# Will this change to a Trainium2 kernel pass its check?

The kernel runs 3 model parts in a row (sana, mpt1b, qwenmoe) on the 8 cores of one Trainium2 chip. It is written with Tile and Bass and kept as a source tree under src/, which a build step joins into one file. The check builds it, runs it in the instruction-level simulator with the race detector on, and compares the outputs with a reference. The source before the change passes.

## The change

~~~diff
--- a/src/common/late_mean.py
+++ b/src/common/late_mean.py
@@ -29,6 +29,20 @@
             done = kn.nc.tensor.matmul(ps[:, b * P : b * P + w], lhsT=one, rhs=kn.const.ident[0:w, 0:w], start=part == 0, stop=part == parts - 1)
     kn.evac.copy(out, ps[:], engine)
     return done
+class Filler:
+    def __init__(self, kn, jobs):
+        self.kn, self.todo, self.ps = kn, [(job, k) for job in jobs for k in range(len(job[2]))], None
+    def run(self, n=None):
+        kn, now = self.kn, self.todo[:n]
+        self.todo = self.todo[len(now) :]
+        for (out, vec, rows, weights), k in now:
+            if k == 0:
+                self.ps = kn.psum("aux", list(out.shape), F32)
+            v, last = vec[0 : rows[k], k : k + 1].to_broadcast([rows[k], P]), k == len(rows) - 1
+            one = kn.nc.tensor.matmul(self.ps[:], lhsT=v, rhs=weights[k][0 : rows[k]], start=k == 0, stop=last)
+            if last:
+                kn.evac.copy(out, self.ps[:], "act")
+        return one
 def scaled(kn, out, x, shift, gain):
     kn.nc.vector.scalar_tensor_tensor(out=out, in0=x, scalar=shift, in1=gain, op0=ALU.subtract, op1=ALU.mult)
 def moments(kn, name, key, s, eps, shift):
--- a/src/mpt1b/qkv.py
+++ b/src/mpt1b/qkv.py
@@ -31,12 +31,12 @@
         for i, (out, by) in enumerate(outs):
             kn.evac.scale(out, t[:, i * COLS : (i + 1) * COLS], by, "act")
     return qk
-def sums(kn, n):
-    weights = [kn["mpt1b_v"][k] if n == "v" else kn["mpt1b_qk"][k][:, "qk".index(n), :] for k in range(KT)]
-    return late_mean.sums(kn, kn["m_g_a_col"], [P] * KT, weights)
-def spread_sums(kn, n, columns):
-    out = kn.kept.get("qkv_g") or kn.keep("qkv_g", [P, 3, COLS], F32)
-    kn.kept["event", "m_sums", n] = late_mean.spread(kn, out[:, "qkv".index(n), :], columns, 0, "act")
+def sums(kn):
+    out, jobs, vec = kn.keep("qkv_g", [P, 3, COLS], F32), [], kn["m_g_a_col"][:, 0, :]
+    for i, n in enumerate("qkv"):
+        weights = [kn["mpt1b_v"][k] if n == "v" else kn["mpt1b_qk"][k][:, i, :] for k in range(KT)]
+        jobs.append((out[:, i, :], vec, [P] * KT, weights))
+    return late_mean.Filler(kn, jobs)
 def turn_qk(kn, s, qk):
     ps = transpose.blocks(kn, qk, 4)
     qt = kn.keep("m_qt", [P, HEADS, P], BF16, slot=s)
--- a/src/sana/up.py
+++ b/src/sana/up.py
@@ -15,14 +15,11 @@
         parts.append([(P, 0, main), (96, 16, tail)])
     return [late_mean.column_loads(kn, "gb_m_col", parts)]
 def sums(kn):
-    vec = kn["gb_m_col"]
-    for v in range(2):
-        kn.nc.vector.memset(vec[96:97, v, 17:18], float(v))
-    return late_mean.sums(kn, vec, [P] * 16 + [96, 97], [kn["sana_wup"][k] for k in range(18)])
-def spread_sums(kn, columns):
+    vec, jobs, weights = kn["gb_m_col"], [], [kn["sana_wup"][k] for k in range(18)]
+    kn.nc.vector.memset(vec[96:97, 1, 17:18], 1.0)
     for v, of in enumerate("gb"):
-        out = kn.keep(f"up_{of}", [P, COLS], F32)
-        kn.kept["event", "up_sums", of] = late_mean.spread(kn, out[:], columns, v, "act")
+        jobs.append((kn.keep(f"up_{of}", [P, COLS], F32)[:], vec[:, v, :], [P] * 16 + [96, 96 + v], weights))
+    return late_mean.Filler(kn, jobs)
 def shift(kn, s):
     return kn["ln1_mv"][:, s, 0:1]
 def scaled(kn, s):
--- a/src/schedule.py
+++ b/src/schedule.py
@@ -69,37 +69,29 @@
     kn.stream.load(weights[:2])
     kn.stream.hold("q", 3)
     kn.stream.load(weights[2:])
-    h = None
+    sums = up.sums(kn)
     for s in range(3):
         oproj.project_out(kn, s)
-        if s:
-            up.send_normal(kn, s - 1, h)
-        else:
+        h = up.scaled(kn, s)
+        if s == 0:
             last = mix.turn_mix(kn, mixes[3], "mix3")
-        h = up.scaled(kn, s)
+        sums.run(7)
+        up.send_normal(kn, s, h)
         oproj.send_stats(kn, s)
-    columns = up.sums(kn)
-    up.send_normal(kn, 2, h)
-    up.spread_sums(kn, columns)
-    for s in range(3):
-        hidden = up.up(kn, s)
-        if s:
-            up.send_hidden(kn, s - 1, h)
-        h = hidden
-    columns = {"q": mpt_qkv.sums(kn, "q")}
-    up.send_hidden(kn, 2, h)
-    columns["k"] = mpt_qkv.sums(kn, "k")
+    sums.run()
+    sums = mpt_qkv.sums(kn)
+    for s in range(3):
+        h = up.up(kn, s)
+        sums.run(10)
+        up.send_hidden(kn, s, h)
     for s in range(3):
         down.down(kn, s)
-        if s:
-            norms.send_first(kn, s - 1, h)
         h = norms.first(kn, s)
+        sums.run(5)
+        norms.send_first(kn, s, h)
         down.send_stats(kn, s)
-    columns["v"] = mpt_qkv.sums(kn, "v")
-    norms.send_first(kn, 2, h)
+    kn.kept["event", "m_sums"] = sums.run()
     down.send_rows(kn, (0,))
-    for n, c in columns.items():
-        mpt_qkv.spread_sums(kn, n, c)
     return last
 def mpt1b(kn, last):
     mpt_qkv.prepare(kn)
@@ -107,7 +99,7 @@
     qk, ps, pts = {}, {}, {}
     def turn_qk(s):
         mpt_qkv.turn_qk(kn, s, qk[s])
-    kn.stream.hold("m_sums", "v")
+    kn.stream.hold("m_sums")
     kn.stream.load(mpt_loads.output(kn) + mpt_loads.up(kn), limit=4096)
     accs = mpt_qkv.begin(kn, 0)
     mpt_qkv.moments(kn, 0)
~~~

## Review

The change adds a Filler class to src/common/late_mean.py, and src/sana/up.py and src/mpt1b/qkv.py use it in place of late_mean.sums and late_mean.spread. What does the present src/common/late_mean.py do with column sums, PSUM tiles, weights and the returned instruction?

~~~text
$ cat -n src/common/late_mean.py | sed -n '1,70p'
1	from src.common import norm
2	from src.common.base import ALU, BF16, F32, P
3	def column_loads(kn, name, vectors):
4	    kts = max(first + src.shape[1] for parts in vectors for _, first, src in parts)
5	    t = kn.keep(name, [P, len(vectors), kts], BF16)
6	    return t, [(t[0:rows, v, first : first + src.shape[1]], src) for v, parts in enumerate(vectors) for rows, first, src in parts]
7	def sums(kn, vec, rows, weights):
8	    width, last = weights[0].shape[-1], len(rows) - 1
9	    blocks = [(b, min(P, width - b * P)) for b in range(-(-width // P))]
10	    shape = [P, len(blocks), vec.shape[1]]
11	    ps, out = kn.psum("aux", shape, F32), kn.tile("sum_cols", [P, 2, *shape[1:]], BF16)
12	    for b, w in blocks:
13	        for k, n in enumerate(rows):
14	            at = slice(b * P, b * P + w)
15	            kn.nc.tensor.matmul(ps[0:w, b, :], lhsT=weights[k][0:n, at], rhs=vec[0:n, :, k], start=k == 0, stop=k == last)
16	    full = width // P
17	    for w, at in ((P, slice(0, full)), (width % P, slice(full, full + 1))):
18	        if w:
19	            high, low, exact = out[0:w, 0, at, :], out[0:w, 1, at, :], ps[0:w, at, :]
20	            kn.nc.vector.tensor_copy(out=high, in_=exact)
21	            kn.nc.vector.tensor_tensor(out=low, in0=exact, in1=high, op=ALU.subtract)
22	    return out, blocks
23	def spread(kn, out, columns, vector, engine, parts=2):
24	    cols, blocks = columns
25	    ps = kn.psum("aux", list(out.shape), F32)
26	    for b, w in blocks:
27	        for part in range(parts):
28	            one = cols[0:w, part, b, vector : vector + 1].to_broadcast([w, P])
29	            done = kn.nc.tensor.matmul(ps[:, b * P : b * P + w], lhsT=one, rhs=kn.const.ident[0:w, 0:w], start=part == 0, stop=part == parts - 1)
30	    kn.evac.copy(out, ps[:], engine)
31	    return done
32	def scaled(kn, out, x, shift, gain):
33	    kn.nc.vector.scalar_tensor_tensor(out=out, in0=x, scalar=shift, in1=gain, op0=ALU.subtract, op1=ALU.mult)
34	def moments(kn, name, key, s, eps, shift):
35	    mv, r = kn.keep(name, [P, 2], F32, slot=(key, s)), kn.keep("m_rstd", [P, 1], F32, slot=(key, s))
36	    norm.gathered_into(kn, mv[:], (key, s))
37	    norm.rstd(kn, r[:], mv[:, 1:2], eps)
38	    rest = mv[:, 1:2]
39	    kn.nc.vector.tensor_tensor(out=rest, in0=mv[:, 0:1], in1=shift, op=ALU.subtract)
40	    return rest, r[:]
41	def without_mean(kn, out, acc, mean, sums):
42	    return kn.nc.vector.scalar_tensor_tensor(out=out, in0=sums, scalar=mean, in1=acc, op0=ALU.mult, op1=ALU.subtract, reverse1=True)
~~~

The old sums hold one short aux tile per call and leave bfloat16 columns; spread fills a second one. Filler keeps one aux tile open across calls. What does src/schedule.py place between those calls?

~~~text
$ cat -n src/schedule.py | sed -n '1,80p'
1	from concourse import mybir
2	from src.common import arms, vectors
3	from src.common.base import F32, P
4	from src.common.consts import Constants
5	from src.common.rows import OwnRows
6	from src.mpt1b import attend, norms, out
7	from src.mpt1b import loads as mpt_loads
8	from src.mpt1b import mlp as mpt_mlp
9	from src.mpt1b import oproj as mpt_oproj
10	from src.mpt1b import qkv as mpt_qkv
11	from src.qwenmoe import attend as q_attend
12	from src.qwenmoe import keys
13	from src.qwenmoe import loads as q_loads
14	from src.qwenmoe import norm as q_norm
15	from src.qwenmoe import oproj as q_oproj
16	from src.qwenmoe import qkv as q_qkv
17	from src.sana import down, ln1, loads, mix, oproj, qkv, state, up
18	def head(kn):
19	    load = kn.stream.load
20	    load([ln1.load(kn, 0), ln1.load(kn, 1), ln1.vector_loads(kn)], kn.nc.scalar)
21	    kv = loads.heads(kn, "kv", (0, 4, 8, 12, 17))
22	    load([*kv[0:4], ln1.load(kn, 2), *kv[4:6], ln1.load(kn, 3), *kv[6:]])
23	    load(loads.heads(kn, "q", (0, 8, 17)))
24	    kn.const = Constants(kn)
25	    ln1.prepare(kn)
26	    rows = OwnRows(kn, [oproj.bias_row(kn), up.gain_row(kn), *norms.gain_rows(kn)])
27	    kn.keep("keep_last", [P, 1], F32)
28	    for rank in arms.ranks(kn, mybir.EngineType.Pool):
29	        mix.prepare(kn, rank)
30	        rows.load(rank)
31	    ln1.moments(kn, 0)
32	    ln1.on_act(kn, 1, 0)
33	    vectors.turn(kn, "ln1_vec", kn["vec_rows"])
34	    xs = [ln1.normal(kn, 0)]
35	    ln1.on_act(kn, 1, 1)
36	    xs.append(ln1.normal(kn, 1))
37	    ln1.bias_rows(kn)
38	    qkv.prepare(kn)
39	    later = []
40	    def more(s):
41	        ln1.moments(kn, s)
42	        later.append(ln1.normal(kn, s))
43	    qkv.keys_values(kn, (0, 1), xs, True, [lambda: more(2), lambda: more(3)])
44	    load(loads.output(kn))
45	    load(loads.up(kn))
46	    load(loads.down(kn))
47	    kn.stream.small(up.vector_loads(kn) + norms.gain_loads(kn) + attend.slope_loads(kn))
48	    for prepare in (state.prepare, down.prepare, keys.prepare, attend.prepare, kn.const.attention):
49	        prepare(kn)
50	    qkv.keys_values(kn, (2, 3), later)
51	    return rows
52	def sana(kn, rows):
53	    mixes = {}
54	    qkv.prepare_rows(kn)
55	    qs = {0: qkv.queries(kn, 0)}
56	    state.collect(kn)
57	    kn.const.sequences(kn)
58	    rows.spread(range(0, 2))
59	    oproj.residual(kn)
60	    for s in range(1, 4):
61	        qs[s] = qkv.queries(kn, s)
62	        if s > 1:
63	            mix.send_mix(kn, s - 2, mix.turn_mix(kn, mixes[s - 2]))
64	        rows.spread(range(s + 1, s + 2))
65	        mixes[s - 1] = mix.mix(kn, s - 1, qkv.turn_queries(kn, qs[s - 1]))
66	    mix.send_mix(kn, 2, mix.turn_mix(kn, mixes[2]))
67	    mixes[3] = mix.mix(kn, 3, qkv.turn_queries(kn, qs[3]))
68	    weights = mpt_loads.qkv(kn)
69	    kn.stream.load(weights[:2])
70	    kn.stream.hold("q", 3)
71	    kn.stream.load(weights[2:])
72	    h = None
73	    for s in range(3):
74	        oproj.project_out(kn, s)
75	        if s:
76	            up.send_normal(kn, s - 1, h)
77	        else:
78	            last = mix.turn_mix(kn, mixes[3], "mix3")
79	        h = up.scaled(kn, s)
80	        oproj.send_stats(kn, s)
~~~

What does the rest of src/schedule.py do after the sums, and which holds on m_sums does it make?

~~~text
$ cat -n src/schedule.py | sed -n '80,158p'
80	        oproj.send_stats(kn, s)
81	    columns = up.sums(kn)
82	    up.send_normal(kn, 2, h)
83	    up.spread_sums(kn, columns)
84	    for s in range(3):
85	        hidden = up.up(kn, s)
86	        if s:
87	            up.send_hidden(kn, s - 1, h)
88	        h = hidden
89	    columns = {"q": mpt_qkv.sums(kn, "q")}
90	    up.send_hidden(kn, 2, h)
91	    columns["k"] = mpt_qkv.sums(kn, "k")
92	    for s in range(3):
93	        down.down(kn, s)
94	        if s:
95	            norms.send_first(kn, s - 1, h)
96	        h = norms.first(kn, s)
97	        down.send_stats(kn, s)
98	    columns["v"] = mpt_qkv.sums(kn, "v")
99	    norms.send_first(kn, 2, h)
100	    down.send_rows(kn, (0,))
101	    for n, c in columns.items():
102	        mpt_qkv.spread_sums(kn, n, c)
103	    return last
104	def mpt1b(kn, last):
105	    mpt_qkv.prepare(kn)
106	    mpt_oproj.prepare(kn)
107	    qk, ps, pts = {}, {}, {}
108	    def turn_qk(s):
109	        mpt_qkv.turn_qk(kn, s, qk[s])
110	    kn.stream.hold("m_sums", "v")
111	    kn.stream.load(mpt_loads.output(kn) + mpt_loads.up(kn), limit=4096)
112	    accs = mpt_qkv.begin(kn, 0)
113	    mpt_qkv.moments(kn, 0)
114	    qk[0] = mpt_qkv.finish(kn, 0, accs)
115	    attend.slope_rows(kn)
116	    mpt_qkv.moments(kn, 1)
117	    accs = mpt_qkv.begin(kn, 1, lambda: turn_qk(0))
118	    ps[0] = attend.scores(kn, 0)
119	    qk[1] = mpt_qkv.finish(kn, 1, accs)
120	    mpt_qkv.moments(kn, 2)
121	    pts[0] = attend.turn(kn, 0, ps[0])
122	    accs = mpt_qkv.begin(kn, 2, lambda: turn_qk(1))
123	    attend.send_mix(kn, 0, pts[0])
124	    early, late = mpt_loads.down(kn)
125	    kn.stream.hold("m_mix", 0)
126	    kn.stream.load(early[:2], limit=2048)
127	    ps[1] = attend.scores(kn, 1)
128	    qk[2] = mpt_qkv.finish(kn, 2, accs)
129	    pts[1] = attend.turn(kn, 1, ps[1])
130	    attend.send_mix(kn, 1, pts[1])
131	    mix.send_mix(kn, 3, last)
132	    turn_qk(2)
133	    ps[2] = attend.scores(kn, 2)
134	    columns = [mpt_mlp.sums(kn, i) for i in range(2)]
135	    attend.send_mix(kn, 2, attend.turn(kn, 2, ps[2]))
136	    kn.ex.settle(1)
137	    mpt_oproj.project(kn, 0)
138	    h = norms.second(kn, 0)
139	    mpt_oproj.send_stats(kn, 0)
140	    for i, c in enumerate(columns):
141	        mpt_mlp.spread_sums(kn, i, c)
142	    norms.send_second(kn, 0, h)
143	    mpt_oproj.project(kn, 1)
144	    h = norms.second(kn, 1)
145	    mpt_oproj.send_stats(kn, 1)
146	    oproj.project_out(kn, 3)
147	    normal = up.scaled(kn, 3)
148	    oproj.send_stats(kn, 3)
149	    norms.send_second(kn, 1, h)
150	    up.send_normal(kn, 3, normal)
151	    hs = {0: mpt_mlp.up(kn, 0)}
152	    kn.stream.hold("m_up", 0)
153	    kn.stream.load(early[2:] + late[:2], limit=2048)
154	    mpt_oproj.project(kn, 2)
155	    h = norms.second(kn, 2)
156	    mpt_oproj.send_stats(kn, 2)
157	    hidden = up.up(kn, 3)
158	    norms.send_second(kn, 2, h)
~~~

The schedule puts Filler calls between projections and sends, and the aux tile of Filler stays open between calls. Where does src/ allocate aux tiles, declare PSUM pools, and read or write the events m_sums and up_sums?

~~~text
$ grep -rnE '"aux"|m_sums|up_sums|def psum|psum_pool|space="PSUM"' src
src/mpt1b/mlp.py:14:    kn.kept["event", "m_up_sums", i] = late_mean.spread(kn, out[:, i * HALF : (i + 1) * HALF], columns, 0, "act", parts=1)
src/mpt1b/attend.py:21:        sc = kn.psum("aux", [P, n], F32)
src/mpt1b/qkv.py:39:    kn.kept["event", "m_sums", n] = late_mean.spread(kn, out[:, "qkv".index(n), :], columns, 0, "act")
src/mpt1b/out.py:7:    acc, got = kn.psum("aux", [P, COLS], F32), received(kn, s)
src/qwenmoe/attend.py:15:    pe, sc = kn.nc.tensor, kn.psum("aux", [PAIRS, PAST + 1], F32)
src/qwenmoe/attend.py:34:    ps, new = kn.psum("tp", [P, 2, PAIRS], BF16), kn.psum("aux", [P, PAIRS], F32)
src/qwenmoe/qkv.py:23:    r, two, by = norm.scale(kn), scratch.view(kn, "scale2"), kn.psum("aux", [P, SEQS], F32)
src/qwenmoe/qkv.py:38:    dve, vec, two, ps = kn.nc.vector, kn["q_vec"], scratch.view(kn, "split"), kn.psum("aux", [P, 2 * HEADS * SEQS], F32)
src/qwenmoe/keys.py:15:    raw, ps = kn["k_raw", i], kn.psum("tp" if engine == "act" else "aux", [P, STEP, P], BF16)
src/sana/mix.py:6:    ps = kn.psum("aux", [P, HW + 16], F32)
src/sana/state.py:8:    ps = kn.psum("aux", [P, 3, 132], F32)
src/sana/up.py:25:        kn.kept["event", "up_sums", of] = late_mean.spread(kn, out[:], columns, v, "act")
src/schedule.py:110:    kn.stream.hold("m_sums", "v")
src/common/arena.py:19:    def psum(self, tag, shape, dtype):
src/common/rows.py:23:            ps = kn.psum("aux", [P, b - a], F32)
src/common/late_mean.py:11:    ps, out = kn.psum("aux", shape, F32), kn.tile("sum_cols", [P, 2, *shape[1:]], BF16)
src/common/late_mean.py:25:    ps = kn.psum("aux", list(out.shape), F32)
src/memory.py:28:BANKS = {"acc": (0, 4), "tp": (4, 2), "aux": (6, 2)}
~~~

The grep shows hold m_sums v at line 110, and the BANKS table in src/memory.py gives aux two banks from bank 6. Which byte ranges of SBUF do the names qkv_g, up_g and up_b take?

~~~text
$ cat -n src/memory.py | sed -n '1,80p'
1	from src.mpt1b.plan import PLACES as MPT1B
2	from src.qwenmoe.plan import PLACES as QWENMOE
3	from src.sana.plan import PLACES as SANA
4	REGIONS = {
5	    "g0": 20480,
6	    "g1": 20480,
7	    "x": 17920,
8	    "kt": 16384,
9	    "st": 2624,
10	    "r1": 32768,
11	    "r2": 32768,
12	    "r3": 24576,
13	    "r4": 8192,
14	    "con": 3904,
15	    "a": 8192,
16	    "b": 11264,
17	    "c": 10560,
18	    "d": 2688,
19	}
20	COMMON = {
21	    "g0": ("g0", 0, 1), "g1": ("g1", 0, 1), "x": ("x", 0, 1), "stats": ("st", 0, 1),
22	    "ident": ("con", 0, 1), "block": ("con", 256, 1), "causal": ("con", 512, 1),
23	    "vec_rows": ("con", 768, 1), "ln1_vec": ("con", 1024, 1), "ln_stats": ("con", 1184, 2),
24	    "sum16": ("con", 1440, 1), "odd16": ("con", 1472, 1), "ones": ("con", 1504, 1), "half": ("con", 1536, 1),
25	    "sum_cols": ("con", 1664, 3), "stat_out": ("d", 896, 8), "mean_var": ("con", 1760, 4), "rstd": ("con", 1888, 2),
26	}
27	PLACES = COMMON | SANA | MPT1B | QWENMOE
28	BANKS = {"acc": (0, 4), "tp": (4, 2), "aux": (6, 2)}
~~~

The diff shows the sums of src/sana/up.py. Who reads up_g, up_b and gb_m_col, and what do scaled, send_normal, up and send_hidden put on the engines?

~~~text
$ cat -n src/sana/up.py | sed -n '1,80p'
1	from src.common import late_mean
2	from src.common.base import ACTF, ALU, BF16, F32, P
3	from src.common.columns import send, turn
4	from src.common.split import TAIL
5	from src.sana.config import COLS, EPS, HID_P
6	from src.sana.project import project
7	def gain_row(kn):
8	    g = kn.keep("sana_g_m", [P, COLS], BF16)
9	    return g[:], kn.ins["sana_g_m"]
10	def vector_loads(kn):
11	    parts = []
12	    for key in ("g_m", "b_m"):
13	        v = kn.ins[f"sana_{key}"]
14	        main, tail = v[0:2048].rearrange("(p k) -> p k", k=16), v[2048:].rearrange("(q a) -> q a", a=2)
15	        parts.append([(P, 0, main), (96, 16, tail)])
16	    return [late_mean.column_loads(kn, "gb_m_col", parts)]
17	def sums(kn):
18	    vec = kn["gb_m_col"]
19	    for v in range(2):
20	        kn.nc.vector.memset(vec[96:97, v, 17:18], float(v))
21	    return late_mean.sums(kn, vec, [P] * 16 + [96, 97], [kn["sana_wup"][k] for k in range(18)])
22	def spread_sums(kn, columns):
23	    for v, of in enumerate("gb"):
24	        out = kn.keep(f"up_{of}", [P, COLS], F32)
25	        kn.kept["event", "up_sums", of] = late_mean.spread(kn, out[:], columns, v, "act")
26	def shift(kn, s):
27	    return kn["ln1_mv"][:, s, 0:1]
28	def scaled(kn, s):
29	    h = kn["rows"].next()
30	    late_mean.scaled(kn, h[:, 0:COLS], kn["res", s][:], shift(kn, s), kn["sana_g_m"][:])
31	    return h
32	def send_normal(kn, s, h):
33	    send(kn, ("h2", s), kn["g1"][:, s], turn(kn, h, "cols", 3, "act", ways=2), tail=TAIL, spread=16)
34	def up(kn, s):
35	    acc = project(kn, "up", kn["g1"], kn["sana_wup"], s, [P] * 16 + [96, 96])
36	    (mean, r), t, h = late_mean.moments(kn, "sana_mv", "x2", s, EPS, shift(kn, s)), kn.tile("scaled", [P, COLS], F32), kn["rows"].next()
37	    late_mean.without_mean(kn, t[:], acc[:], mean, kn["up_g"][:])
38	    kn.nc.vector.scalar_tensor_tensor(out=t[:], in0=t[:], scalar=r, in1=kn["up_b"][:], op0=ALU.mult, op1=ALU.add)
39	    kn.nc.scalar.activation(out=h[:, 0:COLS], in_=t[:], func=ACTF.Gelu_apprx_tanh)
40	    return h
41	def send_hidden(kn, s, h):
42	    send(kn, ("hid", s), kn["g0"][:, s], turn(kn, h[:, 0:COLS], "cols", 4, "dve", ways=4), spread=HID_P // 8)
~~~

The diff shows the sums of src/mpt1b/qkv.py. Where is qkv_g made and read, and where is m_g_a_col read?

~~~text
$ cat -n src/mpt1b/qkv.py | sed -n '1,70p'
1	from src.common import late_mean, transpose
2	from src.common.base import ALU, BF16, F32, P
3	from src.common.matmul import accumulate
4	from src.mpt1b import norms
5	from src.mpt1b.config import COLS, HEADS, KT, SCALE, SLOTS
6	def prepare(kn):
7	    kn.keep("m_v", [P, SLOTS, COLS], BF16)
8	    kn.keep("m_kt", [P, HEADS, SLOTS * P], BF16)
9	def begin(kn, s, between=lambda: None):
10	    accs = kn.psum("acc", [P, 2, COLS], F32), kn.psum("acc", [P, COLS], F32)
11	    multiply(kn, s, accs, range(KT // 4))
12	    between()
13	    kn.kept["event", "m_begin", s] = multiply(kn, s, accs, range(KT // 4, KT // 2))
14	    return accs
15	def multiply(kn, s, accs, ks):
16	    outs = [(a[:], [kn[n][k] for k in ks]) for a, n in zip(accs, ("mpt1b_qk", "mpt1b_v"))]
17	    return accumulate(kn, [kn["g1"][:, s, k, :] for k in ks], outs, first=ks[0] == 0, last=ks[-1] == KT - 1)
18	def moments(kn, s):
19	    kn.kept["moments", s] = mean, r = norms.moments(kn, "x3", s)
20	    rq = kn.keep("m_rq", [P, 1], F32, slot=s)
21	    kn.nc.vector.tensor_scalar(out=rq[:], in0=r, scalar1=SCALE, scalar2=None, op0=ALU.mult)
22	def finish(kn, s, accs):
23	    kn.kept["event", "m_qkv", s] = multiply(kn, s, accs, range(KT // 2, KT))
24	    mean, r = kn["moments", s]
25	    g, qk, v = kn["qkv_g"], kn.tile("m_qk", [P, 2 * COLS], BF16), kn["m_v"][:, s, :]
26	    for acc, sums, outs in ((accs[0], g[:, 0:2, :], ((qk[:, 0:COLS], kn["m_rq", s][:]), (qk[:, COLS:], r))), (accs[1], g[:, 2:3, :], ((v, r),))):
27	        t = kn.tile("m_free", [P, 2 * COLS], F32)
28	        n = len(outs) * COLS
29	        flat = acc[:].rearrange("p a b -> p (a b)") if len(outs) > 1 else acc[:]
30	        late_mean.without_mean(kn, t[:, 0:n], flat, mean, sums.rearrange("p a b -> p (a b)"))
31	        for i, (out, by) in enumerate(outs):
32	            kn.evac.scale(out, t[:, i * COLS : (i + 1) * COLS], by, "act")
33	    return qk
34	def sums(kn, n):
35	    weights = [kn["mpt1b_v"][k] if n == "v" else kn["mpt1b_qk"][k][:, "qk".index(n), :] for k in range(KT)]
36	    return late_mean.sums(kn, kn["m_g_a_col"], [P] * KT, weights)
37	def spread_sums(kn, n, columns):
38	    out = kn.kept.get("qkv_g") or kn.keep("qkv_g", [P, 3, COLS], F32)
39	    kn.kept["event", "m_sums", n] = late_mean.spread(kn, out[:, "qkv".index(n), :], columns, 0, "act")
40	def turn_qk(kn, s, qk):
41	    ps = transpose.blocks(kn, qk, 4)
42	    qt = kn.keep("m_qt", [P, HEADS, P], BF16, slot=s)
43	    kn.evac.copy(qt[:], ps[:, 0:2, :], "dve")
44	    kn.evac.copy(kn["m_kt"][:, :, s * P : (s + 1) * P], ps[:, 2:4, :], "dve")
~~~

The change keeps up_g, up_b and qkv_g earlier. Where does the Sana plan put up_g and up_b?

~~~text
$ cat -n src/sana/plan.py | sed -n '1,60p'
1	W = 280 * 18 * 2
2	QKV = 288 * 18 * 2
3	PLACES = {
4	    "sana_wk": ("r1", 0, 1), "sana_wv": ("r1", QKV, 1), "sana_wq": ("r1", 2 * QKV, 1),
5	    "sana_wo": ("r2", 0, 1), "sana_wup": ("r2", W, 1), "sana_wdown": ("r2", 2 * W, 1),
6	    "sana_k": ("b", 0, 1), "sana_v": ("b", 2304, 1), "cols": ("kt", 8832, 7),
7	    "sana_qt": ("b", 5120, 2), "state": ("b", 6656, 1), "key_sum": ("b", 7424, 1), "den": ("b", 7456, 2), "scaled": ("kt", 7680, 1),
8	    "xn": ("r3", 0, 4), "res": ("c", 0, 1), "x3": ("c", 4480, 1),
9	    "rows0": ("c", 6720, 1), "rows1": ("c", 7488, 1), "rows2": ("c", 8256, 1), "rows3": ("c", 9024, 1), "rows4": ("c", 9792, 1),
10	    "mix3": ("a", 0, 1), "own_rows": ("a", 4096, 1), "keep_last": ("b", 8672, 1), "sana_g_m": ("d", 0, 1), "gb_m_col": ("con", 3712, 1),
11	    "ln1_mv": ("kt", 16000, 1), "ln1_sum": ("con", 1568, 3), "ln1_square": ("kt", 8832, 1), "sana_mv": ("kt", 16032, 4), "up_g": ("kt", 5120, 1), "up_b": ("kt", 6240, 1), "b_o": ("kt", 2240, 1),
12	}
~~~

Where does the MPT plan put qkv_g, m_g_a_col, mpt1b_qk and mpt1b_v, and which names lie on the same bytes?

~~~text
$ cat -n src/mpt1b/plan.py | sed -n '1,60p'
1	ROWS = 16 * 256 * 2
2	PLACES = {
3	    "mpt1b_qk": ("r3", 0, 1), "mpt1b_v": ("r3", 2 * ROWS, 1), "mpt1b_o": ("r4", 0, 1),
4	    "mpt_up": ("r1", 0, 1), "mpt_down0": ("x", 0, 1), "mpt_down1": ("r2", 0, 1),
5	    "m_qk": ("b", 0, 2), "m_v": ("b", 2048, 1), "m_kt": ("b", 3584, 1), "m_qt": ("b", 5120, 3), "m_p": ("b", 6656, 4), "m_pt": ("b", 9728, 2),
6	    "m_hid": ("b", 0, 2), "m_hid_t": ("b", 4096, 2), "m_part": ("r4", 0, 2),
7	    "m_x2": ("c", 0, 1), "y1": ("b", 9728, 3), "m_rows": ("kt", 4096, 2), "m_cols": ("kt", 0, 7),
8	    "slope": ("con", 1952, 1), "slope_row": ("con", 1984, 1), "place": ("con", 2496, 1),
9	    "m_max": ("con", 3264, 4), "m_sum": ("con", 3392, 4), "m_rstd": ("d", 576, 10), "late_mv": ("con", 3520, 6), "m_g_a_col": ("con", 3840, 1), "m_g_m_col": ("con", 3872, 1), "m_up_g": ("a", 0, 1),
10	    "qkv_g": ("a", 1024, 1), "m_free": ("a", 4096, 2), "m_rq": ("con", 1568, 3), "gains": ("d", 1152, 1),
11	}
~~~

The plans put up_g at kt 5120, up_b at kt 6240 and qkv_g at a 1024. What is KT in each config, since it sets the fill counts?

~~~text
$ grep -rnE '^(COLS|KT|KTS|D|HID|HID_P|HEADS|STEP|TAIL|P|SLOTS|HALF|PAD)\b.*=|^[A-Z_, ]+ = ' src
src/mpt1b/config.py:1:D = 2048
src/mpt1b/config.py:2:KT = 16
src/mpt1b/config.py:3:HEADS, E = 2, 128
src/mpt1b/config.py:4:COLS = HEADS * E
src/mpt1b/config.py:5:UP = 1024
src/mpt1b/config.py:6:SLOTS = 3
src/mpt1b/config.py:7:EPS = 1e-5
src/mpt1b/config.py:8:SCALE = 0.088388348
src/mpt1b/mlp.py:8:HALF = 512
src/mpt1b/plan.py:1:ROWS = 16 * 256 * 2
src/mpt1b/plan.py:2:PLACES = {
src/mpt1b/attend.py:5:ROWS = 33
src/mpt1b/out.py:5:FIRST = 32
src/main.py:9:AXES = ("core_a", "core_b", "hbm")
src/main.py:10:SETS = 20
src/qwenmoe/norm.py:5:ROWS = 32
src/qwenmoe/config.py:1:D = 2048
src/qwenmoe/config.py:2:KT = 16
src/qwenmoe/config.py:3:SEQS = 16
src/qwenmoe/config.py:4:HEADS, E = 2, 128
src/qwenmoe/config.py:5:COLS = HEADS * E
src/qwenmoe/config.py:6:PAST = 256
src/qwenmoe/config.py:7:PAIRS = SEQS * HEADS
src/qwenmoe/config.py:8:EPS = 1e-6
src/qwenmoe/config.py:9:SCALE = 0.088388348
src/qwenmoe/config.py:10:TOKENS = slice(1, 32, 2)
src/qwenmoe/scratch.py:2:SIZE = {F32: 4, BF16: 2}
src/qwenmoe/scratch.py:3:VIEWS = {
src/qwenmoe/plan.py:1:ROWS = 16 * 256 * 2
src/qwenmoe/plan.py:2:PLACES = {
src/qwenmoe/attend.py:5:NEW = PAST
src/qwenmoe/qkv.py:5:COS, SIN = 6, 7
src/qwenmoe/oproj.py:7:CHUNK = 512
src/qwenmoe/keys.py:5:STEP, CHUNKS = 8, 8
src/qwenmoe/keys.py:6:QUARTER = STEP * CHUNKS
src/sana/config.py:2:D = 2240
src/sana/config.py:3:SLOTS = (128, 256, 384, 0)
src/sana/config.py:4:KT = 18
src/sana/config.py:5:HEADS, E = 9, 32
src/sana/config.py:6:HW = HEADS * E
(84 lines in all)
~~~

KT is 16 for mpt1b and qwenmoe and 18 for sana, and the fills leave work for the last run. The reordered sends write g1 and g0 on peers. Who writes and reads g0, g1 and rows?

~~~text
$ grep -rnE 'kn\["g[01]"\]|ex\.send|\bsend\(|keep\("(g0|g1|x|stats|res|b_o|x3)|kn\["rows"\]|gathered' src
src/mpt1b/mlp.py:18:    lhs = [kn["g1"][:, s, k, :] for k in range(KT)]
src/mpt1b/mlp.py:47:    kn.ex.send(("part", s), got, part[:].rearrange("p (r c) -> p r c", c=COLS), "R p S c -> S p R c", spread="rearrange")
src/mpt1b/mlp.py:50:    return kn["g0"][:, s, 0:16, :].rearrange("p (r c) t -> p r (c t)", c=2)
src/mpt1b/attend.py:42:    send(kn, ("m_mix", s), kn["g0"][:, s], mix)
src/mpt1b/qkv.py:17:    return accumulate(kn, [kn["g1"][:, s, k, :] for k in ks], outs, first=ks[0] == 0, last=ks[-1] == KT - 1)
src/mpt1b/out.py:13:    return kn["g1"][0:FIRST, 0, 0:16, :].rearrange("p k t -> p (k t)")
src/mpt1b/out.py:23:    rank0.send(kn, parts, done)
src/mpt1b/norms.py:19:    send(kn, (to, s), kn["g1"][:, s], turn(kn, h, "m_cols", 2, "act", ways=2), spread=16)
src/mpt1b/oproj.py:11:    kn.kept["event", "m_o", s] = accumulate(kn, [kn["g0"][:, s, k, :] for k in range(KT)], [(acc[:], [w[k] for k in range(KT)])])
src/main.py:21:        kn.keep("g0", [P, 4, 20, P], BF16)
src/main.py:22:        kn.keep("g1", [P, 4, 20, P], BF16)
src/main.py:25:        kn.keep("stats", [P, 11, 8, 6], F32)
src/qwenmoe/norm.py:15:    send(kn, ("q_h", 0), kn["q_ht"], out, spread=16)
src/qwenmoe/norm.py:17:    mv = norm.gathered(kn, ("q_x", 0), SEQS)
src/qwenmoe/oproj.py:15:    rank0.send(kn, [(lambda r: got[SEQS * r : SEQS * (r + 1), :], part)], [got])
src/qwenmoe/oproj.py:17:    return kn["g0"][:, 0, 0:16, :].rearrange("p k t -> p (k t)")
src/sana/down.py:6:    kn.keep("x3", [P, 4, COLS], BF16)
src/sana/down.py:7:    kn.nc.gpsimd.memset(kn["g0"][96:P, :, HID_KT - 1, :], 1.0)
src/sana/down.py:9:    acc = project(kn, "down", kn["g0"], kn["sana_wdown"], s, [HID_P] * (HID_KT - 1) + [HID_P + 1])
src/sana/down.py:21:    rank0.send(kn, parts, done)
src/sana/mix.py:17:    out = kn["rows"].next()
src/sana/mix.py:25:    send(kn, ("mix", s), kn["g0"][:, s], cols, spread=16)
src/sana/up.py:29:    h = kn["rows"].next()
src/sana/up.py:33:    send(kn, ("h2", s), kn["g1"][:, s], turn(kn, h, "cols", 3, "act", ways=2), tail=TAIL, spread=16)
src/sana/up.py:35:    acc = project(kn, "up", kn["g1"], kn["sana_wup"], s, [P] * 16 + [96, 96])
src/sana/up.py:36:    (mean, r), t, h = late_mean.moments(kn, "sana_mv", "x2", s, EPS, shift(kn, s)), kn.tile("scaled", [P, COLS], F32), kn["rows"].next()
src/sana/up.py:42:    send(kn, ("hid", s), kn["g0"][:, s], turn(kn, h[:, 0:COLS], "cols", 4, "dve", ways=4), spread=HID_P // 8)
src/sana/qkv.py:15:    return [kn["g1"][0 : k_rows(k), s, k, :] for k in ks]
src/sana/qkv.py:46:    q = kn["rows"].next()
src/sana/ln1.py:20:        kn.nc.gpsimd.memset(kn["g1"][p : p + 1, :, KT - 1, :], 1.0)
src/sana/ln1.py:40:    nc, vec, dst = kn.nc, kn["ln1_vec"], kn["g1"]
src/sana/oproj.py:7:    b = kn.keep("b_o", [P, COLS], BF16)
src/sana/oproj.py:17:    acc = project(kn, "o", kn["g0"], kn["sana_wo"], s, [P] * KT)
src/common/norm.py:7:    kn.ex.send(key, dst, st[rows, :], "R p c -> S p R c")
src/common/norm.py:18:def gathered(kn, key, n=P):
src/common/norm.py:20:def gathered_into(kn, out, key):
src/common/rank0.py:8:def send(kn, parts, buffers):
src/common/columns.py:6:def send(kn, key, dst, cols, tail=0, spread=0):
src/common/columns.py:11:        kn.ex.send(key, done[0], cols[:, 0:blocks, :], SPREAD, sizes={"q": spread})
src/common/columns.py:14:        kn.ex.send(key, done[0], cols[:, 0:blocks, :], MAIN)
(43 lines in all)
~~~

src/schedule.py shows the calls from queries to send_mix, but not the body of queries. What orders a peer's reads of g1 slot s before its mix s leaves, in src/sana/qkv.py?

~~~text
$ cat -n src/sana/qkv.py | sed -n '1,60p'
1	from src.common.base import BF16, F32, P
2	from src.common.columns import turn
3	from src.common.matmul import accumulate
4	from src.common.rows import Padded
5	from src.sana import ln1
6	from src.sana.config import COLS, HW, KT
7	def prepare(kn):
8	    kn.keep("sana_k", [P, 4, HW], BF16)
9	    kn.keep("sana_v", [P, 4, HW], BF16)
10	def prepare_rows(kn):
11	    kn.kept["rows"] = Padded(kn, "rows", COLS, 5)
12	def k_rows(k):
13	    return P if k < KT - 1 else 65
14	def operands(kn, s, ks):
15	    return [kn["g1"][0 : k_rows(k), s, k, :] for k in ks]
16	def weights(kn, name, ks):
17	    return [kn[f"sana_w{name}"][k][0 : k_rows(k)] for k in ks]
18	def keys_values(kn, slots, xs, apart=False, between=()):
19	    accs = [[kn.psum("acc", [P, HW], F32) for _ in range(2)] for _ in slots]
20	    def multiply(ks, these):
21	        for s in these:
22	            pk, pv = accs[slots.index(s)]
23	            outs = [(pk[:], weights(kn, "k", ks)), (pv[:], weights(kn, "v", ks))]
24	            accumulate(kn, operands(kn, s, ks), outs, first=ks[0] == 0, last=ks[-1] == KT - 1)
25	    first, *rest = ln1.CHUNKS
26	    ahead = first if apart else None
27	    if apart:
28	        for s, x, engine in zip(slots, xs, ("act", "dve")):
29	            if s != slots[0]:
30	                multiply(first, slots[:1])
31	            ln1.turn(kn, first, (s,), [x], engine)
32	    else:
33	        ln1.turn(kn, first, slots, xs, "act")
34	    for i, ks in enumerate(ln1.CHUNKS):
35	        for c in rest[i : i + 1]:
36	            ln1.turn(kn, c, slots, xs, "act")
37	        multiply(ks, slots[1:] if ks is ahead else slots)
38	        for step in between[i : i + 1]:
39	            step()
40	    for s, (pk, pv) in zip(slots, accs):
41	        kn.evac.relu(kn["sana_k"][:, s, :], pk[:], "act")
42	        kn.evac.copy(kn["sana_v"][:, s, :], pv[:], "dve")
43	def queries(kn, s):
44	    pq, ks = kn.psum("acc", [P, HW], F32), range(KT)
45	    kn.kept["event", "q", s] = accumulate(kn, operands(kn, s, ks), [(pq[:], weights(kn, "q", ks))])
46	    q = kn["rows"].next()
47	    kn.evac.relu(q[:, 0:HW], pq[:], "act")
48	    return q
49	def turn_queries(kn, q):
50	    return turn(kn, q, "sana_qt", 3, "dve")
~~~

src/sana/qkv.py lines 43 to 47 show queries s reading g1 slot s on PE before its row leaves, so mix s from a peer follows those reads. Does the changed kernel pass?

## Verdict

1. The change accumulates late-mean sums directly in PSUM through Filler, between projection and send, and sends each slot one step earlier.
2. Bytes: up_g and up_b take kt 5120 to 7360; cols starts at 8832 and m_rows ends at 4096 + 2 x 512 = 5120. qkv_g takes a 1024 to 4096; m_free starts at 4096.
3. PSUM: Filler holds one of two aux banks. The aux users that grep listed outside src/common/late_mean.py, among them mix, state, rows and attention, stand outside the window in src/schedule.py.
4. Counts: 36 Sana steps give 7 + 7 + 7 + 15; 48 MPT steps give 30 + 15 + 3, so the last run returns a matmul and hold m_sums finds its key.
5. Bias: vector 1 uses 97 rows with row 96 set to 1.0; vector 0 uses 96, which equals its old zero.
6. Heaviest risk, earlier peer writes: h2 s needs mix s from peers, which follows queries s on PE; hid s needs h2 s, after project_out s; h1 s needs hid s, after up s. Each read precedes the overwrite.

Forecast: passes.

## The check

~~~text
tile_stack_sana_mpt1b_qwenmoe.py: 52 modules, 1571 lines
Relative error of output 0 in the simulator: 2.700e-03
Relative error of output 1 in the simulator: 4.009e-03
Relative error of output 2 in the simulator: 4.818e-03
1 passed
~~~

## What the pass rests on

The check passed with relative errors up to 4.818e-03. The open accumulation of Filler holds an aux bank across sends. Which bank tag do the transposes of each send take in src/common/transpose.py?

~~~text
$ grep -rnE . src/common/transpose.py
1:from src.common.base import BF16, P
2:def blocks(kn, src, n, rows=P, ways=1):
3:    width = P if ways == 1 else src.shape[1] // ways if n == ways else P
4:    ps = kn.psum("tp", [width, n, rows], BF16)
5:    for c in range(n):
6:        if c < ways and ways > 1:
7:            col = src[:, 0 : ways * width].rearrange("t (i c) -> t c i", c=ways)[:, c, :]
8:        else:
9:            col = src[:, c * P : (c + 1) * P]
10:        kn.nc.tensor.transpose(out=ps[:, c, :], in_=col, identity=kn.const.ident[0:rows, 0:rows])
11:    return ps
~~~

src/common/transpose.py line 4 takes each transpose tile from tp, so the aux tag keeps the open accumulation of Filler apart from them. What does the check report when Filler takes its tile from tp instead?

The safety likely rests on the bank choice in Filler.run. A sum of 18 matmuls stays open over runs of 7, 7 and 7, and send_normal of slots 0 and 1 transposes in between. In aux no tile of those steps competes. In tp, with two slots, the sum takes one slot, the transpose of slot 0 takes the other, and the transpose of slot 1 wants the slot of the sum. Its release needs the copy after matmul 18, which stands behind that transpose in program order. The scheduler should find the cycle.

~~~diff
--- a/src/common/late_mean.py
+++ b/src/common/late_mean.py
@@ -37,7 +37,7 @@
         self.todo = self.todo[len(now) :]
         for (out, vec, rows, weights), k in now:
             if k == 0:
-                self.ps = kn.psum("aux", list(out.shape), F32)
+                self.ps = kn.psum("tp", list(out.shape), F32)
             v, last = vec[0 : rows[k], k : k + 1].to_broadcast([rows[k], P]), k == len(rows) - 1
             one = kn.nc.tensor.matmul(self.ps[:], lhsT=v, rhs=weights[k][0 : rows[k]], start=k == 0, stop=last)
             if last:
~~~

Likely a deadlock at the build: Tile's scheduler should report a wait for a tile slot of tp, at the transpose of send_normal for slot 1, with the tile of Filler not released. The simulator should not run.

~~~text
tile_stack_sana_mpt1b_qwenmoe.py: 52 modules, 1571 lines
Relative error of output 0 in the simulator: 2.700e-03
Relative error of output 1 in the simulator: 4.009e-03
Relative error of output 2 in the simulator: 4.818e-03
1 passed
~~~

The variant passed with the same three errors, so the tp choice did not close a cycle. Does the row count of vector 0 guard the row 96 that the change no longer clears?

The change drops the memset of gb_m_col at row 96, vector 0, column 17 and guards that by the row count 96 + v, which is 96 for vector 0. column_loads fills rows 0 to 95 of column 17, and the memset left in src/sana/up.py fills row 96 of vector 1. With 97 rows for both, matmul 18 of the first sum reads row 96 of vector 0, which neither of them writes. The check of tensor reads should then stop the run with an uninitialized or conflicting read.

~~~diff
--- a/src/sana/up.py
+++ b/src/sana/up.py
@@ -18,7 +18,7 @@
     vec, jobs, weights = kn["gb_m_col"], [], [kn["sana_wup"][k] for k in range(18)]
     kn.nc.vector.memset(vec[96:97, 1, 17:18], 1.0)
     for v, of in enumerate("gb"):
-        jobs.append((kn.keep(f"up_{of}", [P, COLS], F32)[:], vec[:, v, :], [P] * 16 + [96, 96 + v], weights))
+        jobs.append((kn.keep(f"up_{of}", [P, COLS], F32)[:], vec[:, v, :], [P] * 16 + [96, 97], weights))
     return late_mean.Filler(kn, jobs)
 def shift(kn, s):
     return kn["ln1_mv"][:, s, 0:1]
~~~

Likely a bad read: the simulator should stop a matmul on PE in src/common/late_mean.py, in Filler.run, reading gb_m_col at partition 96, with an uninitialized or potentially conflicting message. The build should be accepted.

~~~text
tile_stack_sana_mpt1b_qwenmoe.py: 52 modules, 1571 lines
E   concourse.bass_interp.WorkerFailure: Worker process crashed during simulation: 2 (exit code 1), 3 (exit code 1), 4 (exit code 1), 5 (exit code 1), 6 (exit code 1), 7 (exit code 1), 8 (exit code 1)
E   Worker 2 raised RuntimeError: Attempt to read data for sbuf tensor gb_m_col_1449 (id: 61) accessed memory that's partially uninitialized [len(self.mem_ids) = 269]
E   caused by RuntimeError: in instruction I-7847: OpDebugInfo(OpDebugInfoData { op_name: None, tensorizer_id: None, filename: Some("tile_stack_sana_mpt1b_qwenmoe.py"), lineno: Some(547), bass_funcname: Some("common_late_mean__Filler.run"), kernel_name: Some("test_tile_stack_sana_mpt1b_qwenmoe:timed_kernel"), 
E   (The other workers' errors are in this exception's `raised`, and on stderr.)
1 failed
~~~

## Why

In src/sana/up.py the change sets row 96, column 17 of gb_m_col for vector 1 alone, and the count 96 + v keeps the last matmul of vector 0 to 96 rows. With 97 rows for both, the run failed in Filler.run on a partially uninitialized read of gb_m_col. That bears out this count; the runs do not isolate the earlier sends or the earlier up_g, up_b and qkv_g.

The verdict held, but the first try slipped where it let the transpose of slot 1 wait for the open sum's slot in tp: that kernel built and passed with the same three errors. Why no deadlock arose was not isolated.

In these runs, the sums passed where row 96, column 17 of gb_m_col was set for each vector whose last matmul read it, and failed where vector 0 read it unset.

Read before the verdict: src/common/late_mean.py:1-70, src/schedule.py:1-80, src/schedule.py:80-158, src/memory.py:1-80, src/sana/up.py:1-80, src/mpt1b/qkv.py:1-70, src/sana/plan.py:1-60, src/mpt1b/plan.py:1-60, src/sana/qkv.py:1-60.
